# Will this change to a Trainium2 kernel pass its check?

The kernel runs 3 model parts in a row (beit, dsv2, gptneo) on the 8 cores of one Trainium2 chip. It is written with Tile and Bass and kept as a source tree under src/, which a build step joins into one file. The check builds it, runs it in the instruction-level simulator with the race detector on, and compares the outputs with a reference. The source before the change passes.

## The change

~~~diff
--- a/src/beit/norm.py
+++ b/src/beit/norm.py
@@ -1,18 +1,19 @@
 from src.beit.config import D, EPS, KT, OWN, T, TT
 from src.common import norms
-from src.common.banks import TURN, WIDE
+from src.common.banks import TURN
 from src.common.types import ALU, BF
 def run(env):
     nc, sb = env.nc, env.sb
-    for pair in ((0, 1), (2, 3)):
-        for t, (mean, rstd) in zip(pair, norms.rows_mean_rstd(env, [sb[f"beit.in{t}"] for t in pair], D, EPS)):
-            nc.vector.tensor_scalar(sb[f"beit.xn{t}"][:], sb[f"beit.in{t}"][:], mean, rstd, ALU.subtract, ALU.mult)
+    for t in range(TT):
+        ((mean, rstd),) = norms.rows_mean_rstd(env, [sb[f"beit.in{t}"]], D, EPS)
+        nc.vector.tensor_scalar(sb[f"beit.xn{t}"][:], sb[f"beit.in{t}"][:], mean, rstd, ALU.subtract, ALU.mult)
     env.vec.turn("beit")
     for j in range(KT):
-        ps = env.ps.take(WIDE, (T,), BF)
+        ps = env.ps.take(TURN, (T,), BF)
         for t in range(TT):
             nc.tensor.transpose(ps[:, t * 128 : (t + 1) * 128], sb[f"beit.xn{t}"][:, j * 128 : (j + 1) * 128], env.k["eye"])
         env.evac.affine(sb["beit.hT"][:, j, :], ps[:], env.vec("beit.g_a", j), env.vec("beit.b_a", j))
+        yield
 def own(env):
     nc, sb = env.nc, env.sb
     ps = env.ps.take(TURN, (KT, OWN), BF)
--- a/src/beit/plan.py
+++ b/src/beit/plan.py
@@ -5,14 +5,15 @@
 from src.common.types import BF, F32, SHARE
 BUFS = [
     *vectors.bufs("beit", VECTORS, "dsv2.hand"),
-    *(Buf(f"beit.in{t}", (D,), BF, "start", "beit.norm") for t in range(TT)),
-    *(Buf(f"beit.xn{t}", (D,), BF, "beit.norm", "beit.norm") for t in range(TT)),
-    Buf("beit.hT", (KT, T), BF, "beit.norm", "beit.qkv"),
+    *(Buf(f"beit.in{t}", (D,), BF, "start", "beit.qkv") for t in range(TT)),
+    *(Buf(f"beit.xn{t}", (D,), BF, "beit.qkv", "beit.qkv") for t in range(TT)),
+    Buf("beit.hT", (KT, T), BF, "beit.qkv", "beit.qkv"),
     *(Buf(f"beit.w_{n}", (KT, 128), BF, "start", "beit.qkv") for n in "qkv"),
-    Buf("beit.x_own", (D,), BF, "start", "beit.norm", OWN),
-    Buf("beit.base_a", (KT, OWN), F32, "beit.norm", "dsv2.hand"),
+    Buf("beit.x_own", (D,), BF, "beit.qkv", "beit.attention", OWN),
+    Buf("beit.base_a", (KT, OWN), F32, "beit.attention", "dsv2.hand"),
     Buf("beit.qT", (T,), BF, "beit.qkv", "beit.attention"),
     Buf("beit.kT", (T,), BF, "beit.qkv", "beit.attention"),
+    Buf("beit.vT", (T,), BF, "beit.qkv", "beit.attention"),
     Buf("beit.v", (TT, HEADS * DH), BF, "beit.qkv", "beit.attention"),
     Buf("beit.bias", (HEADS, SPAN), BF, "start", "beit.attention"),
     *(Buf(f"beit.p{i}", (T,), BF, "beit.attention", "beit.attention") for i in range(4)),
@@ -38,8 +39,8 @@
     ins = env.ins
     whole = lambda tile: tile[:]
     blocks = lambda ap: ap.rearrange("(j p) n -> p j n", p=128)
-    out = [Load(f"beit.in{t}", whole, ins["beit_x"][t * 128 : (t + 1) * 128, :]) for t in range(TT)]
-    out += vectors.loads("beit", VECTORS, ins)
+    out = [Load(f"beit.in{t}", whole, ins["beit_x"][t * 128 : (t + 1) * 128, :], ("sync", "scalar")[t % 2]) for t in range(TT)]
+    out += vectors.loads("beit", VECTORS, ins, "scalar")
     out += [Load(f"beit.w_{n}", whole, blocks(ins[f"beit_w_{n}"][:, :])) for n in "qkv"]
     out.append(Load("beit.bias", whole, windows(ins["beit_pos_bias"])))
     out.append(Load("beit.w_o", whole, blocks(ins["beit_w_o"][:, :])))
--- a/src/beit/qkv.py
+++ b/src/beit/qkv.py
@@ -1,18 +1,21 @@
 from src.beit.config import KT, SCALE, T, TT
-from src.common.banks import WIDE
-from src.common.matmul import accumulate
-from src.common.types import ACT, ALU
+from src.common.banks import TURN, WIDE
+from src.common.types import ACT, ALU, BF
 def run(env):
     nc, sb, hT = env.nc, env.sb, env.sb["beit.hT"]
-    for n in "qk":
-        ps = env.ps.take(WIDE, (T,))
-        accumulate(nc, ps[:], [(sb[f"beit.w_{n}"][:, j, :], hT[:, j, :]) for j in range(KT)])
-        if n == "q":
-            nc.vector.tensor_scalar(sb["beit.qT"][:], ps[:], env.vec("beit.b_q"), SCALE, ALU.add, ALU.mult)
-        else:
-            nc.scalar.activation(sb["beit.kT"][:], ps[:], ACT.Identity, bias=env.vec("beit.b_k"))
-    ps = env.ps.take(WIDE, (TT, 128))
+    q, k, vT = (env.ps.take(WIDE, (T,)) for _ in range(3))
+    yield
+    for j in range(KT):
+        for ps, n in ((q, "q"), (k, "k"), (vT, "v")):
+            nc.tensor.matmul(ps[:], lhsT=sb[f"beit.w_{n}"][:, j, :], rhs=hT[:, j, :], start=j == 0, stop=j == KT - 1)
+        yield
+    nc.vector.tensor_scalar(sb["beit.qT"][:], q[:], env.vec("beit.b_q"), SCALE, ALU.add, ALU.mult)
+    nc.scalar.activation(sb["beit.kT"][:], k[:], ACT.Identity, bias=env.vec("beit.b_k"))
+    env.evac.copy(sb["beit.vT"][:], vT[:])
+def values(env):
+    nc, sb = env.nc, env.sb
+    ps = env.ps.take(TURN, (TT, 128), BF)
     for t in range(TT):
-        accumulate(nc, ps[:, t, :], [(hT[:, j, t * 128 : (t + 1) * 128], sb["beit.w_v"][:, j, :]) for j in range(KT)])
+        nc.tensor.transpose(ps[:, t, :], sb["beit.vT"][:, t * 128 : (t + 1) * 128], env.k["eye"])
     env.evac.copy(sb["beit.v"][:], ps[:])
 
--- a/src/common/consts.py
+++ b/src/common/consts.py
@@ -2,10 +2,12 @@
 from src.common.types import ALU, AX, BF, F32, P
 COLS = {"eye": P, "flip": P, "turn": P, "mask": P, "ones": P, "fold": 16, "twin": P, "twin_turn": P}
 NEVER = -(2.0**100)
-BUFS = [Buf("const.all", (sum(COLS.values()),), BF, "start", "end"), Buf("const.wide", (P + 1,), F32, "start", "neo.attention")]
+BUFS = [Buf("const.all", (sum(COLS.values()),), BF, "start", "end"), Buf("const.wide", (P + 1,), F32, "start", "neo.attention"), Buf("const.idle", (512,), BF, "start", "end")]
 class Consts:
     def __init__(self, nc, arena):
         self.all, self.start, at = arena["const.all"], {}, 0
+        self.idle = arena["const.idle"]
+        nc.vector.memset(self.idle[:], 0.0)
         for n, c in COLS.items():
             self.start[n], at = at, at + c
         nc.gpsimd.memset(self["eye"], 0.0)
--- a/src/common/stream.py
+++ b/src/common/stream.py
@@ -1,15 +1,26 @@
 from typing import NamedTuple
 from src.common.order import after
-RING = 40
+RING = 48
 PIECE = 1024
+LIMIT = 1 << 20
 class Load(NamedTuple):
     buf: str
     dst: object
     src: object
+    queue: str = "sync"
+class Piece(NamedTuple):
+    buf: str
+    dst: object
+    src: object
+    queue: str
+    bytes: int
 def cut(load, tile):
     dst, n = load.dst(tile), load.src.shape[-1]
     k = next(k for k in range(min(n, PIECE), 0, -1) if n % k == 0)
-    return [(dst[..., c : c + k], load.src[..., c : c + k]) for c in range(0, n, k)]
+    size = 2 * k
+    for s in dst.shape[:-1]:
+        size *= s
+    return [Piece(load.buf, dst[..., c : c + k], load.src[..., c : c + k], load.queue, size) for c in range(0, n, k)]
 class Stream:
     def __init__(self, env, loads):
         self.env, self.waiting, self.turn = env, {}, 0
@@ -20,15 +31,28 @@
         loads = self.waiting.pop(stage, ())
         if not loads:
             return
-        pieces = [(load.buf, dst, src) for load in loads for dst, src in cut(load, self.env.sb[load.buf])]
+        pieces = [piece for load in loads for piece in cut(load, self.env.sb[load.buf])]
         names = list(dict.fromkeys(load.buf for load in loads))
         assert len(names) <= RING
         sems = {name: self.sems[(self.turn + i) % RING] for i, name in enumerate(names)}
         self.turn += len(names)
-        done = {(sems[name], 16 * sum(buf == name for buf, _, _ in pieces)): [self.env.sb[name][:]] for name in names}
+        done = {(sems[name], 16 * sum(p.buf == name for p in pieces)): [self.env.sb[name][:]] for name in names}
         with self.env.tc.tile_critical(name=f"stream_{stage.replace('.', '_')}", done=done) as section:
-            for buf, dst, src in pieces:
-                self.env.nc.sync.dma_start(dst, src).then_inc(sems[buf], 16)
+            self._start(pieces, sems)
         if gate is not None:
             after(self.env.tc, section, gate)
+    def _start(self, pieces, sems):
+        nc, count, flying, waited = self.env.nc, {}, [], {}
+        for p in pieces:
+            if p.queue == "sync":
+                while sum(f.bytes for f, _ in flying) + p.bytes > LIMIT and flying:
+                    first, value = flying.pop(0)
+                    waited[first.buf] = value
+                for buf, value in waited.items():
+                    nc.sync.wait_ge(sems[buf], value)
+                waited = {}
+            count[p.buf] = count.get(p.buf, 0) + 16
+            getattr(nc, p.queue).dma_start(p.dst, p.src).then_inc(sems[p.buf], 16)
+            if p.queue == "sync":
+                flying.append((p, count[p.buf]))
 
--- a/src/common/vectors.py
+++ b/src/common/vectors.py
@@ -5,10 +5,10 @@
 def bufs(layer, columns, last):
     n = sum(c[2] for c in columns)
     return [Buf(f"{layer}.vec_rows", (128,), BF, "start", last, n), Buf(f"{layer}.vec", (n,), F32, "start", last)]
-def loads(layer, columns, ins):
+def loads(layer, columns, ins, queue="sync"):
     out, at = [], 0
     for _, source, n in columns:
-        out.append(Load(f"{layer}.vec_rows", lambda tile, at=at, n=n: tile[at : at + n], ins[source][:].rearrange("(j p) -> j p", p=128)))
+        out.append(Load(f"{layer}.vec_rows", lambda tile, at=at, n=n: tile[at : at + n], ins[source][:].rearrange("(j p) -> j p", p=128), queue))
         at += n
     return out
 class Vectors:
--- /dev/null
+++ b/src/common/warm.py
@@ -0,0 +1,7 @@
+from src.common.banks import SMALL
+def spin(env, count, columns=512):
+    ps = env.ps.take(SMALL, (512,))
+    idle = env.k.idle
+    for _ in range(count):
+        env.nc.tensor.matmul(ps[:, :columns], lhsT=idle[:, :128], rhs=idle[:, :columns], start=True, stop=True)
+
--- a/src/dsv2/plan.py
+++ b/src/dsv2/plan.py
@@ -10,7 +10,7 @@
     Buf("dsv2.w_kv", (2, KH, KVW), BF, "start", "dsv2.hand"),
     Buf("dsv2.wf_q", (KH, QW), BF, "beit.ffn", "dsv2.attention"),
     *(Buf(f"dsv2.{n}", (TT, 32), BF, "start", "beit.ffn") for n in ("cos", "sin")),
-    *(Buf(f"dsv2.{n}_own", (32,), BF, "start", "beit.ffn", OWN) for n in ("cos", "sin")),
+    *(Buf(f"dsv2.{n}_own", (32,), BF, "beit.qkv", "beit.ffn", OWN) for n in ("cos", "sin")),
     Buf("dsv2.wide", (TT, 128), BF, "beit.ffn", "beit.ffn"),
     *(Buf(f"dsv2.{n}T", (T,), BF, "beit.ffn", "dsv2.attention") for n in ("cos", "sin")),
     *(Buf(f"dsv2.{n}_ownT", (OWN,), BF, "beit.ffn", "dsv2.hand") for n in ("cos", "sin")),
--- a/src/schedule.py
+++ b/src/schedule.py
@@ -6,7 +6,7 @@
 from src.beit import project as beit_project
 from src.beit import qkv as beit_qkv
 from src.beit.config import ORDER
-from src.common import norms
+from src.common import norms, warm
 from src.common.order import chain, pipeline, weave
 from src.common.order import run as run_all
 from src.common.types import BF, ENG
@@ -27,21 +27,23 @@
 from src.gptneo import project as neo_project
 from src.gptneo import qkv as neo_qkv
 PHASES = [
-    "start", "beit.norm", "beit.qkv", "beit.attention", "beit.ffn", "dsv2.hand", "dsv2.attention", "dsv2.norm",
+    "start", "beit.qkv", "beit.attention", "beit.ffn", "dsv2.hand", "dsv2.attention", "dsv2.norm",
     "dsv2.experts", "neo.cache", "neo.attention", "end",
 ]
 def first_half(env):
     env.phase("start")
-    env.load_own([*beit_plan.own_loads(env), *dsv2_plan.own_loads(env)])
     norms.load_tables(env)
-    env.phase("beit.norm")
-    beit_norm.run(env)
-    beit_norm.own(env)
+    warm.spin(env, 18)
     env.phase("beit.qkv")
     with env.ex.open("beit", [env.sb[n] for n in (*beit_plan.LANDING, *dsv2_plan.HANDED)], 18):
-        beit_qkv.run(env)
+        weave(beit_norm.run(env), beit_qkv.run(env))
+        env.load_own([*beit_plan.own_loads(env), *dsv2_plan.own_loads(env)])
         env.phase("beit.attention")
-        pipeline([beit_attention.run(env, t) for t in ORDER])
+        attention = [beit_attention.run(env, t) for t in ORDER]
+        next(attention[0])
+        beit_qkv.values(env)
+        pipeline(attention)
+        beit_norm.own(env)
         run_all(beit_project.run(env, 0), beit_project.run(env, 1))
         env.tc.no_sync_barrier()
         env.phase("beit.ffn", env.marks["beit.project0"])
~~~

## Review

The diff moves beit.x_own and the dsv2 own tables from phase start to beit.qkv, splits loads over sync and scalar queues, and drops phase beit.norm. src/schedule.py, from the diff, sets these orders. Which phases, gates and exchanges surround first_half, and where does the file still use the phase beit.norm?

~~~text
$ cat -n src/schedule.py | sed -n '1,80p'
1	from src.beit import attention as beit_attention
2	from src.beit import ffn as beit_ffn
3	from src.beit import finish as beit_finish
4	from src.beit import norm as beit_norm
5	from src.beit import plan as beit_plan
6	from src.beit import project as beit_project
7	from src.beit import qkv as beit_qkv
8	from src.beit.config import ORDER
9	from src.common import norms
10	from src.common.order import chain, pipeline, weave
11	from src.common.order import run as run_all
12	from src.common.types import BF, ENG
13	from src.dsv2 import attention as dsv2_attention
14	from src.dsv2 import experts as dsv2_experts
15	from src.dsv2 import finish as dsv2_finish
16	from src.dsv2 import fold as dsv2_fold
17	from src.dsv2 import hand as dsv2_hand
18	from src.dsv2 import lift as dsv2_lift
19	from src.dsv2 import plan as dsv2_plan
20	from src.dsv2 import project as dsv2_project
21	from src.dsv2 import query as dsv2_query
22	from src.gptneo import attention as neo_attention
23	from src.gptneo import cache as neo_cache
24	from src.gptneo import finish as neo_finish
25	from src.gptneo import norm as neo_norm
26	from src.gptneo import plan as neo_plan
27	from src.gptneo import project as neo_project
28	from src.gptneo import qkv as neo_qkv
29	PHASES = [
30	    "start", "beit.norm", "beit.qkv", "beit.attention", "beit.ffn", "dsv2.hand", "dsv2.attention", "dsv2.norm",
31	    "dsv2.experts", "neo.cache", "neo.attention", "end",
32	]
33	def first_half(env):
34	    env.phase("start")
35	    env.load_own([*beit_plan.own_loads(env), *dsv2_plan.own_loads(env)])
36	    norms.load_tables(env)
37	    env.phase("beit.norm")
38	    beit_norm.run(env)
39	    beit_norm.own(env)
40	    env.phase("beit.qkv")
41	    with env.ex.open("beit", [env.sb[n] for n in (*beit_plan.LANDING, *dsv2_plan.HANDED)], 18):
42	        beit_qkv.run(env)
43	        env.phase("beit.attention")
44	        pipeline([beit_attention.run(env, t) for t in ORDER])
45	        run_all(beit_project.run(env, 0), beit_project.run(env, 1))
46	        env.tc.no_sync_barrier()
47	        env.phase("beit.ffn", env.marks["beit.project0"])
48	        env.vec.turn("dsv2")
49	        dsv2_fold.tables(env)
50	        dsv2_fold.run(env)
51	        U = lambda t: beit_ffn.run(env, t)
52	        H = lambda t: chain(beit_finish.run(env, t), dsv2_hand.run(env, t - 1))
53	        pipeline([U(1), U(2), U(3)])
54	        env.phase("dsv2.hand", env.marks["beit.up1"])
55	        weave(H(1), U(0))
56	        pipeline([H(2), H(3), beit_finish.run(env, 0)], lag=3)
57	def second_half(env):
58	    env.phase("dsv2.attention")
59	    env.landing["beit_rows"] = env.nc.dram_tensor("beit_rows", [8, 64, 1024], BF)
60	    env.landing["dsv2_rows"] = env.nc.dram_tensor("dsv2_rows", [3, 8, 16, 2048], BF)
61	    landing = [*(env.sb[n] for n in (*dsv2_plan.LANDING, *neo_plan.LANDING)), *env.landing.values()]
62	    with env.ex.open("dsv2", landing, 16):
63	        block = lambda a: chain(*(stage(env, a) for stage in (dsv2_query.run, dsv2_lift.run, dsv2_attention.run, dsv2_project.run)))
64	        N = lambda a: dsv2_project.norm(env, a)
65	        run_all(block(0))
66	        weave(block(1), chain(block(2)))
67	        env.phase("dsv2.norm", env.marks["dsv2.lift2"])
68	        run_all(N(0), N(1), N(2))
69	        beit_finish.output(env)
70	        env.phase("dsv2.experts")
71	        U = lambda a, *columns: dsv2_experts.up(env, a, *columns)
72	        D, F = (lambda a: dsv2_experts.down(env, a)), (lambda a: dsv2_finish.run(env, a))
73	        run_all(U(0, range(0, 3)))
74	        weave(neo_cache.run(env), U(0, range(3, 7)))
75	        env.phase("neo.cache", env.marks["dsv2.up0"])
76	        run_all(D(0), U(2), D(2))
77	        weave(F(0), U(1, range(0, 4)))
78	        run_all(neo_norm.run(env))
79	        run_all(U(1, range(4, 7)))
80	        env.phase("neo.attention")
~~~

Those lines show load_own and both beit_norm calls ahead of ex.open, and no other use of the phase beit.norm up to line 80; the gates there are env.marks entries. From the diff's names load_own, ps.take and phase: where are load_own, phase, take, the banks, weave, pipeline and the exchange defined, and which lines name beit.norm?

~~~text
$ grep -rnE 'load_own|def (phase|take|weave|pipeline|chain|run_all|after|open|turn|run|windows|place|own_loads)\b|SMALL|TURN\b|WIDE\b|beit\.norm|x_own|base_a|sin_own|class |num_semaphores|alloc_semaphore' src
src/gptneo/norm.py:4:def run(env):
src/gptneo/project.py:2:from src.common.banks import WIDE
src/gptneo/project.py:4:def run(env):
src/gptneo/project.py:7:        ps = env.ps.take(WIDE, (512,), rows=B)
src/gptneo/finish.py:1:from src.common.banks import TURN, WIDE
src/gptneo/finish.py:9:        turned = env.ps.take(TURN, (1024,), BF, B)
src/gptneo/finish.py:14:def run(env):
src/gptneo/finish.py:19:        ps = env.ps.take(WIDE, (512,), rows=B)
src/gptneo/attention.py:2:from src.common.banks import SMALL
src/gptneo/attention.py:5:def run(env):
src/gptneo/attention.py:9:    sT = env.ps.take(SMALL, (PAIRS,))
src/gptneo/attention.py:15:    s = env.ps.take(SMALL, (PAST + 1,), rows=PAIRS)
src/gptneo/attention.py:22:    pT = env.ps.take(SMALL, (2, PAIRS))
src/gptneo/attention.py:28:    mix = env.ps.take(SMALL, (PAIRS,))
src/gptneo/cache.py:2:from src.common.banks import TURN
src/gptneo/cache.py:4:def run(env):
src/gptneo/cache.py:8:            ps = env.ps.take(TURN, (8, PAST), BF)
src/gptneo/qkv.py:2:from src.common.banks import SMALL
src/gptneo/qkv.py:4:def run(env):
src/gptneo/qkv.py:6:    ps = env.ps.take(SMALL, (3, PAIRS))
src/schedule.py:30:    "start", "beit.norm", "beit.qkv", "beit.attention", "beit.ffn", "dsv2.hand", "dsv2.attention", "dsv2.norm",
src/schedule.py:35:    env.load_own([*beit_plan.own_loads(env), *dsv2_plan.own_loads(env)])
src/schedule.py:37:    env.phase("beit.norm")
src/schedule.py:83:def run(env):
src/common/reduce.py:1:from src.common.banks import SMALL
src/common/reduce.py:4:    ps = env.ps.take(SMALL, (blocks, SHARE))
src/common/arena.py:5:class Buf(NamedTuple):
src/common/arena.py:31:def place(bufs, stages, tries=60):
src/common/arena.py:45:class Arena:
src/common/banks.py:3:WIDE = (0, 1, 2)
src/common/banks.py:4:TURN = (3, 4)
src/common/banks.py:5:SMALL = (5, 6, 7)
src/common/banks.py:6:class Banks:
src/common/banks.py:9:    def take(self, ring, shape, dtype=F32, rows=P):
src/common/stream.py:5:class Load(NamedTuple):
src/common/stream.py:13:class Stream:
src/common/stream.py:16:        self.sems = [env.tc.alloc_semaphore(f"stream{i}") for i in range(RING)]
src/common/order.py:5:def after(tc, late, early, info=SYNC):
src/common/order.py:7:def run(*threads):
src/common/order.py:11:def pipeline(threads, lag=1):
(125 lines in all)
~~~

That grep gives WIDE, TURN and SMALL in src/common/banks.py and place and Arena in src/common/arena.py; it printed 40 of 125 lines, so the full lists of users and the exchange remain unshown. From the placement hit: when may beit.x_own, beit.in0 and the cos and sin own tables share bytes once their lifetimes move, and does anything guard reuse?

~~~text
$ cat -n src/common/arena.py | sed -n '1,80p'
1	from random import Random
2	from typing import NamedTuple
3	from src.common.types import F32, P
4	ALIGN = 64
5	class Buf(NamedTuple):
6	    name: str
7	    shape: tuple
8	    dtype: object
9	    first: str
10	    last: str
11	    rows: int = P
12	    @property
13	    def bytes(self):
14	        n = 4 if self.dtype == F32 else 2
15	        for s in self.shape:
16	            n *= s
17	        return -(-n // ALIGN) * ALIGN
18	def fit(order, spans):
19	    offsets, done = {}, []
20	    for b in order:
21	        lo, hi = spans[b.name]
22	        taken = sorted((offsets[o.name], offsets[o.name] + o.bytes) for o in done if spans[o.name][0] <= hi and lo <= spans[o.name][1])
23	        spot = 0
24	        for start, end in taken:
25	            if spot + b.bytes <= start:
26	                break
27	            spot = max(spot, end)
28	        offsets[b.name] = spot
29	        done.append(b)
30	    return offsets, max(offsets[b.name] + b.bytes for b in order)
31	def place(bufs, stages, tries=60):
32	    at = {name: i for i, name in enumerate(stages)}
33	    spans = {b.name: (at[b.first], at[b.last]) for b in bufs}
34	    assert len(spans) == len(bufs), "two buffers of one name"
35	    assert all(lo <= hi for lo, hi in spans.values()), "a span that ends before it begins"
36	    life = {b.name: spans[b.name][1] - spans[b.name][0] + 1 for b in bufs}
37	    draw, best = Random(1), None
38	    for n in range(tries):
39	        blur = 0 if n < 2 else 1.5
40	        weight = {b.name: b.bytes * (life[b.name] if n else 1) * 2 ** draw.uniform(-blur, blur) for b in bufs}
41	        found = fit(sorted(bufs, key=lambda b: (-weight[b.name], b.name)), spans)
42	        if best is None or found[1] < best[1]:
43	            best = found
44	    return best
45	class Arena:
46	    def __init__(self, pool, bufs, stages):
47	        self.pool, self.bufs, self.made = pool, {b.name: b for b in bufs}, {}
48	        self.offsets, self.used = place(bufs, stages)
49	        self.at, self.now = {name: i for i, name in enumerate(stages)}, 0
50	    def __getitem__(self, name):
51	        b = self.bufs[name]
52	        assert self.at[b.first] <= self.now <= self.at[b.last], f"{name} used outside {b.first}..{b.last}"
53	        if name not in self.made:
54	            label = name.replace(".", "_")
55	            self.made[name] = self.pool.tile([b.rows, *b.shape], b.dtype, name=label, tag=label, offset=self.offsets[name])
56	        return self.made[name]
~~~

The same grep names src/beit/plan.py's own_loads through the call at src/schedule.py line 35, and the diff edits that file's BUFS, whose entries set lifetimes. Which lifetimes, load lists and own_loads does it hold, and which tiles start or end at beit.qkv and beit.attention beside the moved ones?

~~~text
$ cat -n src/beit/plan.py | sed -n '1,75p'
1	from src.beit.config import D, DH, FF, GROUPS, HEADS, KT, MT, OWN, SPAN, T, TT, VECTORS
2	from src.common import vectors
3	from src.common.arena import Buf
4	from src.common.stream import Load
5	from src.common.types import BF, F32, SHARE
6	BUFS = [
7	    *vectors.bufs("beit", VECTORS, "dsv2.hand"),
8	    *(Buf(f"beit.in{t}", (D,), BF, "start", "beit.norm") for t in range(TT)),
9	    *(Buf(f"beit.xn{t}", (D,), BF, "beit.norm", "beit.norm") for t in range(TT)),
10	    Buf("beit.hT", (KT, T), BF, "beit.norm", "beit.qkv"),
11	    *(Buf(f"beit.w_{n}", (KT, 128), BF, "start", "beit.qkv") for n in "qkv"),
12	    Buf("beit.x_own", (D,), BF, "start", "beit.norm", OWN),
13	    Buf("beit.base_a", (KT, OWN), F32, "beit.norm", "dsv2.hand"),
14	    Buf("beit.qT", (T,), BF, "beit.qkv", "beit.attention"),
15	    Buf("beit.kT", (T,), BF, "beit.qkv", "beit.attention"),
16	    Buf("beit.v", (TT, HEADS * DH), BF, "beit.qkv", "beit.attention"),
17	    Buf("beit.bias", (HEADS, SPAN), BF, "start", "beit.attention"),
18	    *(Buf(f"beit.p{i}", (T,), BF, "beit.attention", "beit.attention") for i in range(4)),
19	    *(Buf(f"beit.pT{i}", (HEADS, TT, 128), BF, "beit.attention", "beit.attention") for i in range(2)),
20	    Buf("beit.mix", (TT, 128), BF, "beit.attention", "beit.attention"),
21	    Buf("beit.w_o", (8, D), BF, "start", "dsv2.hand"),
22	    Buf("beit.x2T", (KT, OWN), F32, "beit.attention", "dsv2.hand"),
23	    Buf("beit.base_m", (KT, OWN), F32, "beit.attention", "dsv2.hand"),
24	    *(Buf(f"beit.h2T{g}", (KT, (b - a) * SHARE), BF, "beit.attention", "dsv2.hand") for g, (a, b) in enumerate(GROUPS)),
25	    Buf("beit.w_up", (KT, FF), BF, "start", "dsv2.hand"),
26	    *(Buf(f"beit.hid{i}", (MT, 128), BF, "beit.ffn", "dsv2.hand") for i in range(2)),
27	    Buf("beit.w_down", (MT, D), BF, "start", "dsv2.hand"),
28	    Buf("beit.part", (TT, D), BF, "beit.ffn", "dsv2.hand"),
29	    Buf("beit.yT", (TT, KT, SHARE), BF, "beit.ffn", "dsv2.norm"),
30	    Buf("beit.y_flat", (KT, OWN), BF, "dsv2.norm", "dsv2.norm"),
31	    Buf("beit.y_rows", (D,), BF, "dsv2.norm", "neo.cache", OWN),
32	    Buf("beit.mix_all", (TT, 128), BF, "beit.qkv", "dsv2.hand"),
33	    *(Buf(f"beit.h2T_all{g}", (8, KT, (b - a) * SHARE), BF, "beit.qkv", "dsv2.hand") for g, (a, b) in enumerate(GROUPS)),
34	    Buf("beit.parts", (TT, D), BF, "beit.qkv", "dsv2.hand"),
35	]
36	LANDING = ("beit.mix_all", "beit.h2T_all0", "beit.h2T_all1", "beit.parts")
37	def loads(env):
38	    ins = env.ins
39	    whole = lambda tile: tile[:]
40	    blocks = lambda ap: ap.rearrange("(j p) n -> p j n", p=128)
41	    out = [Load(f"beit.in{t}", whole, ins["beit_x"][t * 128 : (t + 1) * 128, :]) for t in range(TT)]
42	    out += vectors.loads("beit", VECTORS, ins)
43	    out += [Load(f"beit.w_{n}", whole, blocks(ins[f"beit_w_{n}"][:, :])) for n in "qkv"]
44	    out.append(Load("beit.bias", whole, windows(ins["beit_pos_bias"])))
45	    out.append(Load("beit.w_o", whole, blocks(ins["beit_w_o"][:, :])))
46	    out.append(Load("beit.w_up", whole, blocks(ins["beit_w_up"][:, :])))
47	    out.append(Load("beit.w_down", whole, blocks(ins["beit_w_down"][:, :])))
48	    return out
49	def own_loads(env):
50	    own = env.ins["beit_x"][:, :].rearrange("(a s t) d -> s a t d", a=TT, s=8)
51	    return [("beit.x_own", TT, own)]
52	def windows(bias):
53	    ap = bias[:, :]
54	    return type(ap)(ap.tensor, ap.offset, [[1, 128], [1023, HEADS], [1, SPAN]])
~~~

The arena overlaps bytes only where stage spans miss each other, and its own lines add no waits; own_loads of beit holds x_own, and LANDING tiles start at beit.qkv. The diff edits src/dsv2/plan.py and src/schedule.py line 41 names HANDED there. Which dsv2 tiles do its own_loads, loads and HANDED contain, with which lifetimes?

~~~text
$ cat -n src/dsv2/plan.py | sed -n '1,80p'
1	from src.common import vectors
2	from src.common.arena import Buf
3	from src.common.stream import Load
4	from src.common.types import BF, F32, SHARE
5	from src.dsv2.hand import BLOCKS
6	from src.dsv2.config import D, EXPERT, HEADS, HID, KH, KL, KT, KVW, LIFTW, MT, OWN, QW, SHARED, T, TT, VECTORS
7	BUFS = [
8	    *vectors.bufs("dsv2", VECTORS, "dsv2.norm"),
9	    Buf("dsv2.w_q", (2, KH, QW), BF, "start", "beit.ffn"),
10	    Buf("dsv2.w_kv", (2, KH, KVW), BF, "start", "dsv2.hand"),
11	    Buf("dsv2.wf_q", (KH, QW), BF, "beit.ffn", "dsv2.attention"),
12	    *(Buf(f"dsv2.{n}", (TT, 32), BF, "start", "beit.ffn") for n in ("cos", "sin")),
13	    *(Buf(f"dsv2.{n}_own", (32,), BF, "start", "beit.ffn", OWN) for n in ("cos", "sin")),
14	    Buf("dsv2.wide", (TT, 128), BF, "beit.ffn", "beit.ffn"),
15	    *(Buf(f"dsv2.{n}T", (T,), BF, "beit.ffn", "dsv2.attention") for n in ("cos", "sin")),
16	    *(Buf(f"dsv2.{n}_ownT", (OWN,), BF, "beit.ffn", "dsv2.hand") for n in ("cos", "sin")),
17	    Buf("dsv2.latT_own", (TT, BLOCKS, SHARE), BF, "dsv2.hand", "dsv2.attention"),
18	    Buf("dsv2.qT", (HEADS, T), BF, "dsv2.attention", "dsv2.attention"),
19	    *(Buf(f"dsv2.q_raw{i}", (128,), BF, "dsv2.attention", "dsv2.attention") for i in range(2)),
20	    *(Buf(f"dsv2.q_norm{i}", (128,), F32, "dsv2.attention", "dsv2.attention") for i in range(2)),
21	    *(Buf(f"dsv2.q_sin{i}", (128,), F32, "dsv2.attention", "dsv2.attention") for i in range(2)),
22	    Buf("dsv2.q_rotT", (T,), BF, "dsv2.attention", "dsv2.attention"),
23	    Buf("dsv2.w_lift", (KL, LIFTW), BF, "start", "dsv2.attention"),
24	    *(Buf(f"dsv2.lat_flat{i}", (KL, 128), BF, "dsv2.attention", "dsv2.attention") for i in range(2)),
25	    Buf("dsv2.kT", (HEADS, T), BF, "dsv2.attention", "dsv2.attention"),
26	    Buf("dsv2.k_rotT", (T,), BF, "dsv2.attention", "dsv2.attention"),
27	    Buf("dsv2.v", (TT, 256), BF, "dsv2.attention", "dsv2.attention"),
28	    *(Buf(f"dsv2.p{i}", (T,), BF, "dsv2.attention", "dsv2.attention") for i in range(4)),
29	    *(Buf(f"dsv2.pT{i}", (HEADS, TT, 128), BF, "dsv2.attention", "dsv2.attention") for i in range(2)),
30	    Buf("dsv2.mixT", (TT, HEADS, 128), BF, "dsv2.attention", "dsv2.attention"),
31	    Buf("dsv2.w_o", (2, D), BF, "start", "dsv2.attention"),
32	    *(Buf(f"dsv2.part{i}", (D,), BF, "dsv2.attention", "neo.attention") for i in range(2)),
33	    Buf("dsv2.x2T", (TT, KT, SHARE), F32, "dsv2.norm", "end"),
34	    Buf("dsv2.h2T", (TT, KT, SHARE), BF, "dsv2.norm", "dsv2.experts"),
35	    Buf("dsv2.gate", (T,), BF, "start", "neo.cache"),
36	    Buf("dsv2.gate_mixed", (T,), BF, "start", "neo.cache"),
37	    Buf("dsv2.w_gate", (KT, HID), BF, "beit.ffn", "neo.cache"),
38	    Buf("dsv2.w_up", (KT, HID), BF, "dsv2.hand", "neo.cache"),
39	    *(Buf(f"dsv2.silu{i}", (128,), BF, "dsv2.experts", "neo.attention") for i in range(3)),
40	    *(Buf(f"dsv2.hid{i}", (MT, 128), BF, "dsv2.experts", "neo.attention") for i in range(2)),
41	    Buf("dsv2.w_down", (MT, D), BF, "dsv2.norm", "neo.attention"),
42	    Buf("dsv2.yT", (TT, KT, SHARE), BF, "dsv2.experts", "end"),
43	    Buf("dsv2.y_rows", (D,), BF, "dsv2.experts", "end", SHARE),
44	    Buf("dsv2.hT", (TT, 8, KH, SHARE), BF, "beit.qkv", "dsv2.attention"),
45	    Buf("dsv2.latT", (TT, 8, BLOCKS, SHARE), BF, "beit.qkv", "dsv2.attention"),
46	    Buf("dsv2.parts", (TT, D), BF, "dsv2.attention", "end"),
47	    Buf("dsv2.h2T_all", (TT, 8, KT, SHARE), BF, "dsv2.attention", "neo.cache"),
48	]
49	HANDED = ("dsv2.hT", "dsv2.latT")
50	LANDING = ("dsv2.parts", "dsv2.h2T_all")
51	def loads(env):
52	    ins = env.ins
53	    whole = lambda tile: tile[:]
54	    blocks = lambda ap: ap.rearrange("(j p) n -> p j n", p=128)
55	    halves = lambda ap: ap.rearrange("(h j p) n -> p h j n", h=2, p=128)
56	    out = vectors.loads("dsv2", VECTORS, ins)
57	    out += [Load(f"dsv2.{n}", whole, ins[f"dsv2_{n}"][:, :].rearrange("(a p) c -> p a c", p=128)) for n in ("cos", "sin")]
58	    out += [Load(f"dsv2.w_{n}", lambda tile, h=h: tile[:, h], halves(ins[f"dsv2_w_{n}"][:, :])[:, h]) for n in ("kv", "q") for h in (0, 1)]
59	    out.append(Load("dsv2.w_lift", whole, blocks(ins["dsv2_w_lift"][:, :])))
60	    out.append(Load("dsv2.w_o", whole, blocks(ins["dsv2_w_o"][:, :])))
61	    gates = ins["dsv2_gates"][:, :].rearrange("t x -> (t x)")
62	    out.append(Load("dsv2.gate", whole, gates.partition_broadcast(128)))
63	    out.append(Load("dsv2.gate_mixed", lambda tile: tile[:64, :], gates.partition_broadcast(64)))
64	    for n, shared in (("gate", "sg"), ("up", "su")):
65	        out.append(Load(f"dsv2.w_{n}", lambda tile: tile[:, :, :EXPERT], blocks(ins[f"dsv2_w_{n}"][0])))
66	        out.append(Load(f"dsv2.w_{n}", lambda tile: tile[:, :, EXPERT:], blocks(ins[f"dsv2_w_{shared}"][:, :])))
67	    down, shared, full = ins["dsv2_w_down"][0], ins["dsv2_w_sd"][:, :], EXPERT // 128
68	    out.append(Load("dsv2.w_down", lambda tile: tile[:, :full, :], blocks(down[: full * 128])))
69	    out.append(Load("dsv2.w_down", lambda tile: tile[:64, full, :], down[full * 128 :]))
70	    out.append(Load("dsv2.w_down", lambda tile: tile[64:, full, :], shared[:64]))
71	    out.append(Load("dsv2.w_down", lambda tile: tile[: SHARED - 64, full + 1, :], shared[64:]))
72	    return out
73	def own_loads(env):
74	    return [(f"dsv2.{n}_own", TT, env.ins[f"dsv2_{n}"][:, :].rearrange("(a s t) c -> s a t c", a=TT, s=8)) for n in ("cos", "sin")]
~~~

The schedule hunk moves env.load_own inside env.ex.open, and src/schedule.py line 35 shows the call without its definition; stream.py is in the diff. Where in src are load_own, the exchange, Stream, env.phase and the evac class defined, and which semaphores are allocated in each place?

~~~text
$ grep -rnE 'load_own|Stream\(|alloc_semaphore|Exchange|def phase|tile_critical|tile_pool|Consts\(|Evac|\.release\(|dma_start|mark\(' src
src/main.py:9:from src.common.evac import Evac
src/main.py:10:from src.common.exchange import Exchange
src/main.py:27:        env.ex, env.evac = Exchange(tc), Evac(tc.nc)
src/main.py:29:        env.stream = Stream(env, [*beit_plan.loads(env), *dsv2_plan.loads(env), *neo_plan.loads(env)])
src/main.py:30:        env.k = consts.Consts(tc.nc, env.sb)
src/gptneo/finish.py:22:    nc.sync.dma_start(env.outs[2][:, :], sb["neo.y"][:])
src/schedule.py:35:    env.load_own([*beit_plan.own_loads(env), *dsv2_plan.own_loads(env)])
src/common/stream.py:16:        self.sems = [env.tc.alloc_semaphore(f"stream{i}") for i in range(RING)]
src/common/stream.py:29:        with self.env.tc.tile_critical(name=f"stream_{stage.replace('.', '_')}", done=done) as section:
src/common/stream.py:31:                self.env.nc.sync.dma_start(dst, src).then_inc(sems[buf], 16)
src/common/evac.py:2:class Evac:
src/common/env.py:7:    def phase(self, name, gate=None):
src/common/env.py:10:    def load_own(self, items):
src/common/env.py:15:                self.nc.scalar.dma_start(self.sb[buf][a * rows : (a + 1) * rows], ap[bass.ds(core, 1), a].squeeze(0))
src/common/exchange.py:2:class Exchange:
src/beit/finish.py:23:    nc.sync.dma_start(out, every[:, :, :].rearrange("r (a t) n -> r a t n", a=TT))
src/dsv2/finish.py:18:    nc.sync.dma_start(env.outs[1][a * 128 : (a + 1) * 128, :], every[a].rearrange("r t n -> (r t) n"))
~~~

Those lines list Stream in src/common/stream.py, with its one dma_start on sync and RING semaphores, and load_own in src/common/env.py; w_down of dsv2 has four loads on one tile. From the diff, _start waits mid-section on such counts. What does stream.py set for stage, gate and semaphore turn?

~~~text
$ cat -n src/common/stream.py | sed -n '1,35p'
1	from typing import NamedTuple
2	from src.common.order import after
3	RING = 40
4	PIECE = 1024
5	class Load(NamedTuple):
6	    buf: str
7	    dst: object
8	    src: object
9	def cut(load, tile):
10	    dst, n = load.dst(tile), load.src.shape[-1]
11	    k = next(k for k in range(min(n, PIECE), 0, -1) if n % k == 0)
12	    return [(dst[..., c : c + k], load.src[..., c : c + k]) for c in range(0, n, k)]
13	class Stream:
14	    def __init__(self, env, loads):
15	        self.env, self.waiting, self.turn = env, {}, 0
16	        self.sems = [env.tc.alloc_semaphore(f"stream{i}") for i in range(RING)]
17	        for load in loads:
18	            self.waiting.setdefault(env.sb.bufs[load.buf].first, []).append(load)
19	    def issue(self, stage, gate=None):
20	        loads = self.waiting.pop(stage, ())
21	        if not loads:
22	            return
23	        pieces = [(load.buf, dst, src) for load in loads for dst, src in cut(load, self.env.sb[load.buf])]
24	        names = list(dict.fromkeys(load.buf for load in loads))
25	        assert len(names) <= RING
26	        sems = {name: self.sems[(self.turn + i) % RING] for i, name in enumerate(names)}
27	        self.turn += len(names)
28	        done = {(sems[name], 16 * sum(buf == name for buf, _, _ in pieces)): [self.env.sb[name][:]] for name in names}
29	        with self.env.tc.tile_critical(name=f"stream_{stage.replace('.', '_')}", done=done) as section:
30	            for buf, dst, src in pieces:
31	                self.env.nc.sync.dma_start(dst, src).then_inc(sems[buf], 16)
32	        if gate is not None:
33	            after(self.env.tc, section, gate)
~~~

The diff's _start waits with sync.wait_ge at partial counts, where dsv2.w_down and others get many pieces that each add 16 to one semaphore while later pieces may be in flight. What do the libraries and their stubs state about when a wait counts as a semaphore race?

~~~text
$ grep -rnE '[Ss]emaphore.{0,30}rac|sem_race|racy|SemaphoreRace|ambiguous|different increments|out of order' lib/concourse
(library or docs, not printed)
~~~

The open point is whether pieces in flight on one queue may add to a semaphore in any order. What do the pages in docs say about the order of DMA completions, their increments of 16, partial waits and the race detector?

~~~text
$ grep -rnE '[Rr]ace|then_inc|in order|out of order|complet|wait_ge' docs
(library or docs, not printed)
~~~

The grep in lib pointed to lib/concourse/race_detector.pyi line 42, a semaphore-race class below a general race class, and to lib/concourse/sdma_sim.py line 16, on separate queues. When does the detector reject a wait, and does it order one queue's increments?

~~~text
$ cat -n lib/concourse/race_detector.pyi | sed -n '1,80p'
(library or docs, not printed)
~~~

The stub lines did not show the answer: they name the classes and a completion proof, but no rule for partial counts on one queue. From _start's wait_ge at intermediate values: does any line under docs/trainium-docs/programming-models say whether several outstanding DMAs may share a semaphore with a wait between?

~~~text
$ grep -rnE '(SemaphoreRace|semaphore race|[Oo]ut of order|any order|in flight|same semaphore|share[sd]? (a|one) semaphore|FIFO|same queue|one queue).*(DMA|dma|wait|semaphore|increment)' docs/trainium-docs/programming-models
(library or docs, not printed)
~~~

That grep left partial counts open. From the diff's wait_ge at a count below the total: what do all pages say of several DMAs incrementing one semaphore while a wait is pending?

~~~text
$ grep -rnE 'SemaphoreRace|[Ss]emaphore[ -]race|(intermediate|partial) (count|value|wait|threshold)|(several|two|more|both|outstanding|unfinished|concurrent) (DMAs|transfers).{0,80}semaphore|semaphore.{0,80}(several|two|outstanding|unfinished|concurrent) (DMAs|transfers)|DMAs? .{0,60}(complete|finish)(s)? (in|out of) .{0,12}order' docs
(library or docs, not printed)
~~~

Weave, pipeline, exchange and attention banks were not read. The partial wait weighs most: the diff can wait below a buffer's total, and src/dsv2/plan.py lines 56 to 71 give several loads to some buffers, each with one semaphore. What does the check report?

## Verdict

1. The change interleaves norm with QKV, delays the own loads, adds PE warm-up and throttles sync loads by partial semaphore waits in Stream._start.
2. SBUF: src/common/arena.py lines 18-30 overlap tiles only when their stage spans miss each other. LANDING (src/beit/plan.py lines 32-36) and HANDED (src/dsv2/plan.py lines 44-49) start at beit.qkv, as do the moved own tiles, so these do not share bytes. Stage assertions in lines 50-52 fit the new spans.
3. PSUM: the diff takes three WIDE banks for q, k and vT; src/common/banks.py lines 3-5 give TURN separate banks for norm. Banks.take, weave, pipeline and attention were not read, so a slot cycle stays open, likely harmless.
4. Semaphores: before, src/common/stream.py lines 28-31 exposed only each buffer's total. Now _start waits on the count of a popped piece, while later pieces of that buffer may already be in flight on the same semaphore. src/dsv2/plan.py lines 56-58 and 64-71 give vec_rows, w_kv, w_q, w_gate, w_up and w_down several loads; small vec_rows and w_down pieces can fly together under LIMIT.
5. This risk weighs most. No read line establishes that completions of one queue are ordered, so another piece's increments can likely meet the partial wait. It is weighed as a semaphore race, though the detector's rule remains open.

Forecast: semaphore race.

## The check

~~~text
tile_stack_beit_dsv2_gptneo.py: 43 modules, 1227 lines
E   concourse.bass_interp.WorkerRaceCondition: Worker process crashed during simulation: 1 (exit code 1), 2 (exit code 1), 3 (exit code 1), 4 (exit code 1), 5 (exit code 1), 6 (exit code 1), 7 (exit code 1), 8 (exit code 1)
E   Worker 1 raised bass_rust.SemaphoreRace: SP (I-213) waits for semaphore $119 stream18 >= 16, which can be met by SP (I-209) (incremented it to 16) and also by SP (I-211) (incremented it to 32): on hardware the wait may pass after either.
E   (The other workers' errors are in this exception's `raised`, and on stderr.)
1 failed
~~~

## Finding the cause

The check reports a SemaphoreRace on stream18: SP instruction I-213 waits for at least 16, which I-209 meets by raising it to 16 and I-211 by raising it to 32. From that message, which lines of the changed _start now emit the wait and the two increments, exactly?

~~~text
$ cat -n src/common/stream.py | sed -n '1,60p'
1	from typing import NamedTuple
2	from src.common.order import after
3	RING = 48
4	PIECE = 1024
5	LIMIT = 1 << 20
6	class Load(NamedTuple):
7	    buf: str
8	    dst: object
9	    src: object
10	    queue: str = "sync"
11	class Piece(NamedTuple):
12	    buf: str
13	    dst: object
14	    src: object
15	    queue: str
16	    bytes: int
17	def cut(load, tile):
18	    dst, n = load.dst(tile), load.src.shape[-1]
19	    k = next(k for k in range(min(n, PIECE), 0, -1) if n % k == 0)
20	    size = 2 * k
21	    for s in dst.shape[:-1]:
22	        size *= s
23	    return [Piece(load.buf, dst[..., c : c + k], load.src[..., c : c + k], load.queue, size) for c in range(0, n, k)]
24	class Stream:
25	    def __init__(self, env, loads):
26	        self.env, self.waiting, self.turn = env, {}, 0
27	        self.sems = [env.tc.alloc_semaphore(f"stream{i}") for i in range(RING)]
28	        for load in loads:
29	            self.waiting.setdefault(env.sb.bufs[load.buf].first, []).append(load)
30	    def issue(self, stage, gate=None):
31	        loads = self.waiting.pop(stage, ())
32	        if not loads:
33	            return
34	        pieces = [piece for load in loads for piece in cut(load, self.env.sb[load.buf])]
35	        names = list(dict.fromkeys(load.buf for load in loads))
36	        assert len(names) <= RING
37	        sems = {name: self.sems[(self.turn + i) % RING] for i, name in enumerate(names)}
38	        self.turn += len(names)
39	        done = {(sems[name], 16 * sum(p.buf == name for p in pieces)): [self.env.sb[name][:]] for name in names}
40	        with self.env.tc.tile_critical(name=f"stream_{stage.replace('.', '_')}", done=done) as section:
41	            self._start(pieces, sems)
42	        if gate is not None:
43	            after(self.env.tc, section, gate)
44	    def _start(self, pieces, sems):
45	        nc, count, flying, waited = self.env.nc, {}, [], {}
46	        for p in pieces:
47	            if p.queue == "sync":
48	                while sum(f.bytes for f, _ in flying) + p.bytes > LIMIT and flying:
49	                    first, value = flying.pop(0)
50	                    waited[first.buf] = value
51	                for buf, value in waited.items():
52	                    nc.sync.wait_ge(sems[buf], value)
53	                waited = {}
54	            count[p.buf] = count.get(p.buf, 0) + 16
55	            getattr(nc, p.queue).dma_start(p.dst, p.src).then_inc(sems[p.buf], 16)
56	            if p.queue == "sync":
57	                flying.append((p, count[p.buf]))
~~~

The message gives the semaphore as stream18 and src/dsv2/plan.py lines 56 to 61 list loads in order; the sizes in the config modules were not printed. Which values do D, T, KH, VECTORS and the other sizes hold in the config modules that the plans import, and can two w_o pieces fit under LIMIT?

~~~text
$ grep -rnE '^(D|T|TT|KT|KH|KL|MT|QW|KVW|LIFTW|HID|EXPERT|SHARED|FF|OWN|VECTORS|HEADS|DH|SPAN|[A-Z]+, [A-Z, ]+) ?=' src
src/gptneo/config.py:2:B, D, HEADS, DH, PAST = 16, 2048, 2, 128, 128
src/gptneo/config.py:3:KT = D // 128
src/gptneo/config.py:5:EPS, SCALE = 1e-5, 0.0884
src/gptneo/config.py:10:VECTORS = [("g_a", "gptneo_g_a", KT), ("b_a", "gptneo_b_a", KT)]
src/common/order.py:2:SYNC, LATER = (
src/beit/config.py:2:T, D, FF = 512, 1024, 4096 // 8
src/beit/config.py:3:HEADS, DH = 2, 64
src/beit/config.py:4:KT, TT, MT = D // 128, T // 128, FF // 128
src/beit/config.py:5:OWN = 64
src/beit/config.py:8:SPAN = 1023 - 127
src/beit/config.py:16:VECTORS = [
src/dsv2/config.py:2:T, D, HALF = 384, 2048, 1024
src/dsv2/config.py:3:HEADS, NOPE, ROPE, DV, LORA = 2, 128, 64, 128, 512
src/dsv2/config.py:4:QW, KVW, LIFTW = HEADS * (NOPE + ROPE), LORA + ROPE, HEADS * (NOPE + DV)
src/dsv2/config.py:5:EXPERT, SHARED = 704, 176
src/dsv2/config.py:6:HID = EXPERT + SHARED
src/dsv2/config.py:7:TT, KH, KT, KL, MT = T // 128, HALF // 128, D // 128, LORA // 128, 7
src/dsv2/config.py:8:OWN = 48
src/dsv2/config.py:16:VECTORS = [("g_a", "dsv2_g_a", 2 * KH), ("g_c", "dsv2_g_c", KL), ("g_m", "dsv2_g_m", KT)]
src/dsv2/hand.py:6:KEY, NORM = KL, KL + 1
~~~

The printed result shows worker 1's race alone in full; other workers' errors are said to be on stderr. From the message, which lines in check.log name the same instructions, semaphores or source lines of the other workers, and does any of them name a semaphore other than stream18?

~~~text
$ grep -rnE 'SemaphoreRace|RaceCondition|stream[0-9]+|I-2(09|1[0-3])|\$119' check.log
29:bass_rust.SemaphoreRace: SP (I-213) waits for semaphore $119 stream18 >= 16, which can be met by SP (I-209) (incremented it to 16) and also by SP (I-211) (incremented it to 32): on hardware the wait may pass after either.
43:bass_rust.SemaphoreRace: SP (I-213) waits for semaphore $119 stream18 >= 16, which can be met by SP (I-209) (incremented it to 16) and also by SP (I-211) (incremented it to 32): on hardware the wait may pass after either.
57:bass_rust.SemaphoreRace: SP (I-213) waits for semaphore $119 stream18 >= 16, which can be met by SP (I-209) (incremented it to 16) and also by SP (I-211) (incremented it to 32): on hardware the wait may pass after either.
71:bass_rust.SemaphoreRace: SP (I-213) waits for semaphore $119 stream18 >= 16, which can be met by SP (I-209) (incremented it to 16) and also by SP (I-211) (incremented it to 32): on hardware the wait may pass after either.
85:bass_rust.SemaphoreRace: SP (I-213) waits for semaphore $119 stream18 >= 16, which can be met by SP (I-209) (incremented it to 16) and also by SP (I-211) (incremented it to 32): on hardware the wait may pass after either.
99:bass_rust.SemaphoreRace: SP (I-213) waits for semaphore $119 stream18 >= 16, which can be met by SP (I-209) (incremented it to 16) and also by SP (I-211) (incremented it to 32): on hardware the wait may pass after either.
113:bass_rust.SemaphoreRace: SP (I-213) waits for semaphore $119 stream18 >= 16, which can be met by SP (I-209) (incremented it to 16) and also by SP (I-211) (incremented it to 32): on hardware the wait may pass after either.
127:bass_rust.SemaphoreRace: SP (I-213) waits for semaphore $119 stream18 >= 16, which can be met by SP (I-209) (incremented it to 16) and also by SP (I-211) (incremented it to 32): on hardware the wait may pass after either.
141:E   concourse.bass_interp.WorkerRaceCondition: Worker process crashed during simulation: 1 (exit code 1), 2 (exit code 1), 3 (exit code 1), 4 (exit code 1), 5 (exit code 1), 6 (exit code 1), 7 (exit code 1), 8 (exit code 1)
142:E   Worker 1 raised bass_rust.SemaphoreRace: SP (I-213) waits for semaphore $119 stream18 >= 16, which can be met by SP (I-209) (incremented it to 16) and also by SP (I-211) (incremented it to 32): on hardware the wait may pass after either.
~~~

The loads of Stream come from three plans according to src/main.py line 29, and only two of those plans were read. From that line, which loads does the third plan hold, and which of its tiles enter the start stage?

~~~text
$ grep -rnE 'Load\(|loads\(|, "start", ' src/gptneo/plan.py
33:def loads(env):
38:    out = vectors.loads("neo", VECTORS, ins)
39:    out += [Load("neo.k_past", whole, cache(ins["gptneo_k_past"][:, :, :, :]))]
40:    out += [Load(f"neo.w_{n}", whole, blocks(ins[f"gptneo_w_{n}"][:, :])) for n in "qkv"]
41:    out.append(Load("neo.v_past", whole, cache(ins["gptneo_v_past"][:, :, :, :])))
42:    out.append(Load("neo.w_o", whole, blocks(ins["gptneo_w_o"][:, :])))
43:    out.append(Load("neo.b_o", whole, ins["gptneo_b_o"][:].partition_broadcast(B)))
~~~

The changed file shows lines 48 to 52 popping pieces and waiting for the last count popped of each buffer; check.log names stream18 alone, and the third plan adds loads of several kinds without stages shown. D is 2048 in src/dsv2/config.py. Does waiting for everything issued on the buffer's semaphore cure the race?

The message names an SP wait for stream18 at least 16. Counting the start loads in order puts twelve beit buffers at 0 to 11 and dsv2.vec_rows, cos, sin, w_kv, w_q, w_lift and w_o at 12 to 18, so stream18 is dsv2.w_o. Its shape (2, D) with D = 2048 is cut into two pieces of 128 * 2 * 1024 * 2 = 524288 bytes, which together equal LIMIT (1 << 20) and may fly at once. The next piece, dsv2.gate, would take the bytes in flight past LIMIT, so lines 48 to 50 of src/common/stream.py pop the first w_o piece with value 16 and line 52 waits for 16, while the second piece raises the same semaphore to 32. The diff's line 50 set this off; before, stream sections held no wait_ge.

~~~diff
--- a/src/common/stream.py
+++ b/src/common/stream.py
@@ -45,14 +45,15 @@
         nc, count, flying, waited = self.env.nc, {}, [], {}
         for p in pieces:
             if p.queue == "sync":
-                while sum(f.bytes for f, _ in flying) + p.bytes > LIMIT and flying:
-                    first, value = flying.pop(0)
-                    waited[first.buf] = value
+                while sum(f.bytes for f in flying) + p.bytes > LIMIT and flying:
+                    first = flying[0].buf
+                    flying = [f for f in flying if f.buf != first]
+                    waited[first] = count[first]
                 for buf, value in waited.items():
                     nc.sync.wait_ge(sems[buf], value)
                 waited = {}
             count[p.buf] = count.get(p.buf, 0) + 16
             getattr(nc, p.queue).dma_start(p.dst, p.src).then_inc(sems[p.buf], 16)
             if p.queue == "sync":
-                flying.append((p, count[p.buf]))
+                flying.append(p)
 
~~~

The semaphore race on stream18 should vanish, because each throttle wait then asks for all increments issued so far on that buffer's semaphore, 32 for dsv2.w_o. The kernel likely passes; another fault behind the race, in a part not reached before, remains possible.

~~~text
tile_stack_beit_dsv2_gptneo.py: 43 modules, 1228 lines
Relative error of output 0 in the simulator: 3.434e-03
Relative error of output 1 in the simulator: 5.876e-03
Relative error of output 2 in the simulator: 6.491e-03
1 passed
~~~

The fix was run again with one part left out at a time (lines of the changed kernel):
- src/common/stream.py:48: needed; without it: E   ValueError: too many values to unpack (expected 2)
- src/common/stream.py:57: needed; without it: E   AttributeError: 'tuple' object has no attribute 'bytes'

## Why

In src/common/stream.py, the changed _start pops pieces from flying and makes sync wait for the last count popped of each buffer. Counting the start loads makes stream18 the semaphore of dsv2.w_o, whose two pieces of 524288 bytes together equal LIMIT. Both had been started when dsv2.gate needed room, and only the first was popped, so sync waited for 16. The check raised SemaphoreRace: I-209 could meet that wait at 16, I-211 at 32. The patched kernel waits for count[first], drops all pieces of that buffer from flying, and passed; the runs do not separate the two.

To carry away: in these runs, a wait for one piece's count failed with a second piece already started on its semaphore; waits for all increments started so far held, as did the earlier source, without wait_ge in its stream sections.

Read before the verdict: src/schedule.py:1-80, src/common/arena.py:1-80, src/beit/plan.py:1-75, src/dsv2/plan.py:1-80, src/common/stream.py:1-35, lib/concourse/race_detector.pyi:1-80.
